# Will this change to a Trainium2 kernel pass its check?

The kernel runs 3 model parts in a row (gemma, jetmoe, whisper) on the 8 cores of one Trainium2 chip. It is written with Tile and Bass and kept as a source tree under src/, which a build step joins into one file. The check builds it, runs it in the instruction-level simulator with the race detector on, and compares the outputs with a reference. The source before the change passes.

## The change

~~~diff
--- a/src/common/norms.py
+++ b/src/common/norms.py
@@ -12,8 +12,8 @@
         accum_out=scratch[:, 0:1],
     )
     power(nc, out, scratch[:, 0:1], minus_half)
-def share_row(k, column, row, rows, exchange):
-    ps = k.psum("row", [1, P])
+def share_row(k, column, row, rows, exchange, turn=0):
+    ps = k.psum("row", [1, P], turn=turn)
     product(k.nc, ps[:], column, k.c.ident32[:])
     written = take(k.nc, ACT, row, ps[:])
     exchange.gather_rows(rows, row)
--- a/src/gemma/body.py
+++ b/src/gemma/body.py
@@ -57,15 +57,16 @@
     play(k, order, STAGES, steps)
 def projection_and_norm(k):
     order = """
-        share:0:y a3 o1 a3* o1* load_up warm:4:4 residual:0 share:1:y o2 input:0 share:0:x o2* share:2:y residual:1 o3
-        input:1 share:1:x o3* share:3:y warm:4:4 residual:2
+        share:0:y a3 o1 a3* o1* load_up share:1:y warm:4:6 residual:0 o2 input:0 share:0:x o2* residual:1 o3 share:2:y
+        input:1 share:1:x o3*
     """
     play(k, order, STAGES, k.steps)
 def first_units(k):
     k.hidden_tiles()
     steps = tokens(k, s=mlp_scale) | {f"u{t}": gate_up(k, 0, t, t) for t in range(NT)}
     order = """
-        u0 input:2 share:2:x u0 residual:3 u0 s0 input:3 share:3:x load_second u1 s0* u0* u1 s1 u1 s1* u1* u2 u2 u2 s2
+        u0 share:3:y residual:2 u0 input:2 share:2:x residual:3 u0 s0 input:3 share:3:x load_second u1 s0* u0* u1 s1 u1
+        s1* u1* u2 u2 u2 s2
     """
     play(k, order, STAGES, steps)
     load_gate_up(k, 2, None)
--- a/src/gemma/oproj.py
+++ b/src/gemma/oproj.py
@@ -16,7 +16,7 @@
         k.ex.gather(k.shares[t][:], mine(k, t, n))
         return
     at = 32 * t
-    k.last_row = share_row(k, mine(k, t, n), k.row[at : at + 1, :], k.rows[at : at + 8, :], k.ex)
+    k.last_row = share_row(k, mine(k, t, n), k.row[at : at + 1, :], k.rows[at : at + 8, :], k.ex, t)
 def mean_share(k, values, total):
     square_sum(k.nc, values, total, k.junk[:, 0 : values.shape[1]], ROOT_D)
 def output_projection(k, t):
--- a/src/gemma/plan.py
+++ b/src/gemma/plan.py
@@ -25,7 +25,7 @@
 )
 BANKS = dict(
     xT=(0, 1, 6), rot=7, k=2, v=3, q=(4, 5), scores=6, pT=1, mix=7,
-    gain_a=3, row=5, y=(2, 3), sum_y=0, x1T=0, r2=6,
+    gain_a=3, row=(5, 1, 1, 1), y=(2, 3), sum_y=0, x1T=0, r2=6,
     gate=(4, 2), up=(5, 3),
     gate_pipe=(0, 2, 4), up_pipe=(1, 3, 5),
     y2=(0, 1, 2, 3, 4, 5), sum_y2=7,
~~~

## Review

The change touches src/gemma/body.py, oproj.py, plan.py and src/common/norms.py: it moves share and residual steps and gives the row tile of PSUM a bank per turn. In what order do the steps and stages in src/gemma/body.py run?

~~~text
$ cat -n src/gemma/body.py | sed -n '1,80p'
1	from src.common.exchange import open_exchange
2	from src.common.hw import ACT, DVE, P
3	from src.common.order import play, run
4	from src.common.products import keep_warm
5	from src.common.vectors import one_plus
6	from src.gemma.attention import attend
7	from src.gemma.config import KD, NT
8	from src.gemma.down import down, finish, make_gain, send_x1
9	from src.gemma.loads import (
10	    load_attention, load_down, load_first_up, load_gate_up, load_owned_gain,
11	)
12	from src.gemma.mlp import gate_up, gate_up_pipeline
13	from src.gemma.oproj import make_gains, mlp_input, mlp_scale, output_projection, residual, share
14	from src.gemma.qkv import (
15	    input_scale, input_stats, load_tables, make_mask, project_k, project_q, project_v, rotary_tables, rotate_k,
16	    transpose_x,
17	)
18	def x_on_dve(k, t):
19	    transpose_x(k, t, range(3), DVE)
20	def x_on_both(k, t):
21	    transpose_x(k, t, (0, 1), DVE)
22	    transpose_x(k, t, (2,), ACT)
23	def load_up(k):
24	    load_first_up(k, k.projected)
25	def load_second_group(k):
26	    load_gate_up(k, 1, k.last_x1T)
27	STAGES = dict(
28	    warm=keep_warm, x=x_on_dve, xx=x_on_both, stats=input_stats, scale=input_scale, rotate=rotate_k,
29	    gains=make_gains, load_up=load_up, share=share, residual=residual, input=mlp_input,
30	    load_second=load_second_group,
31	)
32	def tokens(k, **stages):
33	    return {f"{name}{t}": stage(k, t) for name, stage in stages.items() for t in range(NT)}
34	def prologue(k):
35	    received = [*k.k_raw, *k.v, *k.mixT, k.rows, *k.shares, *k.h_main, *k.h_rest]
36	    k.ex = open_exchange(k, received, 24, 6, "a")
37	    load_attention(k)
38	    k.program.rank(DVE)
39	    k.c.make_ones()
40	    load_tables(k)
41	    k.program.rank(ACT)
42	    k.c.make_zeros()
43	    keep_warm(k, 9, 7)
44	    k.c.make_identity()
45	    make_mask(k)
46	    k.ga = one_plus(k, "mid", "ga", k.ga_raw[:], [P, KD])
47	    k.c.make_identity32()
48	    play(k, "x:0 stats:0 warm:4:4 xx:1 stats:1 scale:0", STAGES)
49	def attention(k):
50	    k.steps = steps = tokens(k, q=project_q, a=attend, o=output_projection)
51	    for u in range(2):
52	        steps |= {f"k{u}": project_k(k, u), f"v{u}": project_v(k, u), f"rot{u}": rotary_tables(k, u)}
53	    order = """
54	        k0* v0* xx:2 xx:3 stats:2 stats:3 rot0 k1* rot0* rotate:0 scale:1 v1* rot1
55	        q0* rot1* q1 a0 q1* a0 q2 a1 a0* rotate:1 q2* a1 q3 q3 gains a1* a2 q3* o0 a2 a3 o0* a2*
56	    """
57	    play(k, order, STAGES, steps)
58	def projection_and_norm(k):
59	    order = """
60	        share:0:y a3 o1 a3* o1* load_up warm:4:4 residual:0 share:1:y o2 input:0 share:0:x o2* share:2:y residual:1 o3
61	        input:1 share:1:x o3* share:3:y warm:4:4 residual:2
62	    """
63	    play(k, order, STAGES, k.steps)
64	def first_units(k):
65	    k.hidden_tiles()
66	    steps = tokens(k, s=mlp_scale) | {f"u{t}": gate_up(k, 0, t, t) for t in range(NT)}
67	    order = """
68	        u0 input:2 share:2:x u0 residual:3 u0 s0 input:3 share:3:x load_second u1 s0* u0* u1 s1 u1 s1* u1* u2 u2 u2 s2
69	    """
70	    play(k, order, STAGES, steps)
71	    load_gate_up(k, 2, None)
72	    load_down(k)
73	    load_owned_gain(k)
74	    play(k, "u3 s2* u2* u3 s3 u3 s3* u3*", STAGES, steps)
75	    k.ex.settle()
76	    k.free("w0", "mix")
77	def other_units(k, between):
78	    for n in range(NT, 3 * NT):
79	        g, t = divmod(n, NT)
80	        gate_up_pipeline(k, g, t, n)
~~~

Lines 58-74 of src/gemma/body.py give the two orders: the change lifts share:1:y before residual:0 and puts share:3:y and residual:2 behind the first step of u0. Which tiles and reads do share, residual, mlp_input and output_projection hold?

~~~text
$ cat -n src/gemma/oproj.py | sed -n '1,58p'
1	import concourse.bass as bass
2	from src.common.hw import ALU, BF16, DVE, P
3	from src.common.norms import rsqrt_of_parts, rsqrt_of_rows, share_row, square_sum
4	from src.common.products import accumulate, combine, scaled_sum, take_blocks, take_scaled, transpose_all
5	from src.common.vectors import TokenRow, feature_blocks, one_plus, spread
6	from src.gemma.config import COLS, EPS, ROOT_D
7	def make_gains(k):
8	    k.g_a2 = one_plus(k, "mid", "g_a2", spread(k, k.g2_raw[:], "gain_a")[:], [P, COLS])
9	    k.gm = one_plus(k, "mid", "gm", k.gm_raw[:], [P, 2])
10	    k.gr = one_plus(k, "mid", "gr", k.gr_raw[:], [16, 2])
11	def mine(k, t, n):
12	    at = 6 + "yx".index(n)
13	    return k.r[t][:, at : at + 1]
14	def share(k, t, n):
15	    if n == "x":
16	        k.ex.gather(k.shares[t][:], mine(k, t, n))
17	        return
18	    at = 32 * t
19	    k.last_row = share_row(k, mine(k, t, n), k.row[at : at + 1, :], k.rows[at : at + 8, :], k.ex)
20	def mean_share(k, values, total):
21	    square_sum(k.nc, values, total, k.junk[:, 0 : values.shape[1]], ROOT_D)
22	def output_projection(k, t):
23	    y = k.psum("y", [P, COLS], turn=t)
24	    pairs = [(k.mixT[t][:, i // 2, i % 2, :], k.wo[:, i, :]) for i in range(16)]
25	    accumulate(k.nc, y[:], pairs[:8], stop=False)
26	    yield
27	    k.projected = accumulate(k.nc, y[:], pairs[8:], start=False)
28	    mean_share(k, y[:], mine(k, t, "y"))
29	    combine(k.nc, k.yg[t][:], y[:], k.g_a2[:], ALU.mult)
30	def scale(k, t, n):
31	    if n == "y":
32	        return rsqrt_of_rows(k, "sum_y", k.rows, slice(32 * t, 32 * t + 8), k.r[t][:, 0:2], EPS)
33	    r = k.r[t][:, 2:3]
34	    rsqrt_of_parts(k.nc, r, k.shares[t][:, :, 0], EPS, k.added[t][:], k.c.minus_half[:])
35	    return r
36	def residual(k, t):
37	    r = scale(k, t, "y")
38	    scaled_sum(k.nc, k.x1[:, t, :], k.yg[t][:], r, k.x[t][:, bass.ds(k.program.rank(DVE) * COLS, COLS)])
39	    mean_share(k, k.x1[:, t, :], mine(k, t, "x"))
40	def mlp_input(k, t):
41	    nc, ident = k.nc, k.c.ident[:]
42	    main, rest = feature_blocks(k.x1[:, t, 0:256], 2), feature_blocks(k.x1[:, t, 256:288], 2)
43	    ps = k.psum("x1T", [P, 4, P], BF16)
44	    transpose_all(nc, ident, [(ps[:, j, :], main[:, j, :]) for j in range(2)])
45	    transpose_all(nc, ident, [(ps[0:16, 2 + j, :], rest[:, j, :]) for j in range(2)])
46	    a, b = k.x1T[t]
47	    take_blocks(nc, DVE, a, ps[:, 0:2, :], k.gm)
48	    k.ex.everyone(k.h_main[t][:].rearrange("p (R j) q -> p R j q", j=2), a[:], "R p j q -> S p R j q")
49	    for j in range(2):
50	        k.last_x1T = take_scaled(nc, DVE, b[:, j, :], ps[0:16, 2 + j, :], k.gr[:, j : j + 1])
51	    k.ex.gather_in_turn(k.h_rest[t][:], b[:])
52	def mlp_scale(k, t):
53	    row, r = TokenRow(k, "r2", [k.diag[:, n, :] for n in range(2)]), scale(k, t, "x")
54	    row.diagonal(r)
55	    row.remainder(r)
56	    yield
57	    row.spread()
58	    row.keep(k.r2[:, t, :], DVE)
~~~

In src/gemma/body.py, line 36 opens one exchange for k.rows, k.shares and other received tiles with the numbers 24 and 6. How does src/common/exchange.py order gathers, assign semaphores and count receipts?

~~~text
$ cat -n src/common/exchange.py | sed -n '1,80p'
1	from concourse.kernels.custom_comms import collective
2	from src.common.hw import ALL, ALU, N_CORES, POOL
3	from src.common.topology import arms, increments_to_root
4	RING = 34
5	def open_exchange(k, outs, sends, lanes, stream, patient=True):
6	    program = k.program
7	    n = sends + lanes if program.exchanges else RING
8	    assert sends + lanes <= RING
9	    program.exchanges += 1
10	    block = k.tc.collective(replica_groups=ALL, shared_outs=[o[:] for o in outs], sems=n, stream=stream)
11	    return Exchange(k.tc, block, n - sends - lanes, sends, patient)
12	class Exchange:
13	    def __init__(self, tc, block, spare, sends, patient):
14	        self.tc, self.block, self.patient = tc, block, patient
15	        self.cc = block.__enter__()
16	        slots = list(self.cc.sems)[spare:]
17	        self.arrivals, self.lanes = slots[:sends], slots[sends:]
18	        self.unread = []
19	    def _begin(self, tracked):
20	        lane = None
21	        if tracked:
22	            lane = self.lanes.pop(0)
23	            self.lanes.append(lane)
24	            while self.patient and any(u[0] is lane for u in self.unread):
25	                self._settle_oldest()
26	        return self.arrivals.pop(0), lane
27	    def _sent(self, lane=None, count=0, srcs=()):
28	        if lane is not None:
29	            self.unread.append((lane, count, list(srcs)))
30	        if self.block is not None:
31	            self.block.__exit__(None, None, None)
32	            self.block = None
33	    def meet(self, *outs):
34	        self.cc.wait_entry_barrier(synchronizes=[o[:] for o in outs])
35	        self._sent()
36	    def everyone(self, dst, src, repeat=None, tracked=True, later=False, **pattern):
37	        arrived, lane = self._begin(tracked)
38	        if repeat is not None:
39	            pattern["repeat"] = repeat
40	        inc = self.cc.remote_dma_broadcast_einops(dst, src, remote_sem=arrived, local_sem=lane, **pattern)
41	        self._sent(lane, self.tc.nc.gpsimd.remote_dma_broadcast_local_sem_inc, [src])
42	        if later:
43	            return arrived, inc, dst
44	        self.arrive((arrived, inc, dst))
45	    def gather(self, dst, src):
46	        self.everyone(dst, src, _pattern("R p -> S p R", src))
47	    def gather_rows(self, dst, src):
48	        self.everyone(dst, src, _pattern("R p -> S (R p)", src))
49	    def gather_in_turn(self, dst, src):
50	        self.everyone(dst, src, _pattern("R i -> S (i R)", src))
51	    def scatter(self, dst, src, **how):
52	        return self.everyone(dst, src, rearrange=_pattern("R (S i) -> S i R", src), **how)
53	    def scatter_rows(self, dst, src, **how):
54	        sizes = dict(i=src.shape[0] // N_CORES)
55	        return self.everyone(dst, src, rearrange=_pattern("R (S i) -> S (R i)", src), sizes=sizes, **how)
56	    def scatter_blocks(self, dst, src, **how):
57	        i, blocks = src.shape[0] // N_CORES, src.rearrange("p (c f) -> p c f", c=N_CORES)
58	        return self.everyone(dst, blocks, rearrange="R (S i) c f -> S (c i) R f", sizes=dict(i=i), **how)
59	    def arrive(self, arrival):
60	        slot, inc, dst = arrival
61	        self.cc.wait_inc(slot, inc, acquire=[dst])
62	    def pair(self, moves):
63	        arrived, lane = self._begin(True)
64	        share = 16 // len(moves(0))
65	        for core in arms(self.tc, [POOL]):
66	            self.cc.remote_dma_fused(
67	                [
68	                    core.transfer(core.rank ^ flip, range(n * share, (n + 1) * share), pieces, arrived)
69	                    for n, (flip, pieces) in enumerate(moves(core.rank % 2))
70	                ],
71	                local_sem=lane,
72	            )
73	        every = [piece for parity in range(2) for _, pieces in moves(parity) for piece in pieces]
74	        self._sent(lane, 16, [src for _, src in every])
75	        self.cc.wait_inc(arrived, 16, acquire=[dst for dst, _ in every])
76	    def to_root(self, parts):
77	        arrivals = [self._begin(False)[0] for _ in parts]
78	        for core in arms(self.tc, [POOL]):
79	            for arrived, (slot, src, landing) in zip(arrivals, parts):
80	                if core.rank:
~~~

The change rewrites the row entry of BANKS in src/gemma/plan.py from bank 5 to banks 5, 1, 1, 1. Which other PSUM tiles name bank 1 or bank 5 there?

~~~text
$ cat -n src/gemma/plan.py | sed -n '1,32p'
1	from src.common.arena import SLOT, area
2	REGIONS = dict(
3	    late=area("A", 0, 4416),
4	    rows=area("B"),
5	    mid=area("C"),
6	    x=area("D0"),
7	    xT=area("D1"),
8	    w_in=area("D2"),
9	    mix=area("D3"),
10	    wo=area("E"),
11	    h2=area("F"),
12	    wr=area("G"),
13	    w0=area("H0"),
14	    w1=area("H1"),
15	    w2=area("H2"),
16	    w_down=area("D0 D1 D2", 0, 41472),
17	    x1_own=area("D2", 15872, 2304),
18	    hid=area("E"),
19	    sums=area("C", 2 * SLOT, 1152),
20	    pair=area("H2", 0, 2304),
21	    got=area("F"),
22	    parts=area("G"),
23	    own=area("D0", 0, 4608),
24	    next=area("H2", 4736, 18432),
25	)
26	BANKS = dict(
27	    xT=(0, 1, 6), rot=7, k=2, v=3, q=(4, 5), scores=6, pT=1, mix=7,
28	    gain_a=3, row=5, y=(2, 3), sum_y=0, x1T=0, r2=6,
29	    gate=(4, 2), up=(5, 3),
30	    gate_pipe=(0, 2, 4), up_pipe=(1, 3, 5),
31	    y2=(0, 1, 2, 3, 4, 5), sum_y2=7,
32	)
~~~

The new call k.psum with turn in share_row draws on a tuple of banks. How does src/common/arena.py choose a bank from a tuple, and what does it do about a tile that still lies there?

~~~text
$ cat -n src/common/arena.py | sed -n '1,77p'
1	from math import prod
2	from src.common.hw import BANK, BF16, BYTES, F32
3	SBUF_BYTES = 212832
4	GRAIN = 32
5	SLOT = 8192
6	AREAS = dict(
7	    constants=2080,
8	    A=4576,
9	    B=3840,
10	    C=17984,
11	    D0=18432,
12	    D1=18432,
13	    D2=18432,
14	    D3=18432,
15	    E=9216,
16	    F=18432,
17	    G=9216,
18	    H0=24576,
19	    H1=24576,
20	    H2=24576,
21	)
22	def area(names, at=0, size=None):
23	    order, names = list(AREAS), names.split()
24	    first = order.index(names[0])
25	    assert order[first : first + len(names)] == names, names
26	    whole = sum(AREAS[name] for name in names)
27	    size = whole - at if size is None else size
28	    assert at + size <= whole, (names, at, size)
29	    return sum(AREAS[name] for name in order[:first]) + at, size
30	assert sum(AREAS.values()) <= SBUF_BYTES
31	class Arena:
32	    def __init__(self, sbuf, psum):
33	        self.sbuf, self.psum = sbuf, psum
34	        self.live = []
35	        self.held = {}
36	        self.banks = 0
37	    def place(self, owner, lo, hi, name, shape, dtype):
38	        for a, b, other, tile in self.live:
39	            assert hi <= a or b <= lo, f"{owner} {name} [{lo}, {hi}) would land on {other} {tile} [{a}, {b})"
40	        self.live.append((lo, hi, owner, name))
41	        return self.sbuf.tile(list(shape), dtype, name=f"{owner[0]}_{name}", offset=lo)
42	    def release(self, owner):
43	        self.live = [one for one in self.live if one[2] != owner]
44	    def bank(self, bank, shape, dtype, name):
45	        n = -(-prod(shape[1:]) * BYTES[dtype] // BANK)
46	        taken = self.held.keys() & set(range(bank, bank + n))
47	        assert not taken, f"{name} on banks {taken}, which {self.held} hold"
48	        self.banks += 1
49	        return self.psum.tile(list(shape), dtype, name=f"{name}_{self.banks}", offset=bank * BANK)
50	class Map:
51	    def __init__(self, arena, layer, regions, banks=()):
52	        self.arena, self.layer, self.regions, self.banks = arena, layer, regions, dict(banks)
53	        self.used = dict.fromkeys(regions, 0)
54	    def tile(self, region, name, shape, dtype=BF16):
55	        (base, size), at = self.regions[region], self.used[region]
56	        n = (prod(shape[1:]) * BYTES[dtype] + GRAIN - 1) // GRAIN * GRAIN
57	        assert at + n <= size, f"{self.layer} {region} is full at {name}: {at} + {n} > {size}"
58	        self.used[region] = at + n
59	        return self.arena.place((self.layer, region), base + at, base + at + n, name, shape, dtype)
60	    def free(self, *regions):
61	        for region in regions:
62	            self.used[region] = 0
63	            self.arena.release((self.layer, region))
64	    def close(self):
65	        self.free(*self.regions)
66	        self.let_go()
67	    def hold(self, banks, shape, dtype=F32):
68	        tiles = [self.arena.bank(bank, shape, dtype, f"{self.layer}_held") for bank in banks]
69	        self.arena.held |= dict.fromkeys(banks, self.layer)
70	        return tiles
71	    def let_go(self, *banks):
72	        for bank in banks or [bank for bank, layer in self.arena.held.items() if layer == self.layer]:
73	            del self.arena.held[bank]
74	    def bank(self, use, shape, dtype=F32, turn=0):
75	        banks = self.banks[use] if isinstance(use, str) else use
76	        bank = banks if isinstance(banks, int) else banks[turn % len(banks)]
77	        return self.arena.bank(bank, shape, dtype, f"{self.layer}_{use if isinstance(use, str) else 'bank'}")
~~~

Lines 74-77 of src/common/arena.py pick banks[turn % len(banks)], so row turns 1-3 lie in bank 1, and line 27 of src/gemma/plan.py puts pT there too. Still open are sum_y and x1T in bank 0, and the moved warm. What bank does keep_warm take?

~~~text
$ cat -n src/common/products.py | sed -n '1,54p'
1	from src.common.constants import ZEROS
2	from src.common.hw import ACT, AF, ALU, BF16, DVE, P, engine
3	def accumulate(nc, out, pairs, start=True, stop=True, **how):
4	    pairs = list(pairs)
5	    for n, (lhsT, rhs) in enumerate(pairs):
6	        last = nc.tensor.matmul(out, lhsT, rhs, start=start and n == 0, stop=stop and n == len(pairs) - 1, **how)
7	    return last
8	def product(nc, out, lhsT, rhs, **how):
9	    return accumulate(nc, out, [(lhsT, rhs)], **how)
10	def transpose_all(nc, ident, moves):
11	    for dst, src in moves:
12	        last = nc.tensor.transpose(dst, src, ident)
13	    return last
14	def take(nc, which, dst, src):
15	    if which == ACT:
16	        return nc.scalar.copy(out=dst, in_=src)
17	    return engine(nc, which).tensor_copy(dst, src)
18	def take_scaled(nc, which, dst, src, scale):
19	    if which == ACT:
20	        return nc.scalar.mul(dst, src, scale)
21	    return engine(nc, which).tensor_scalar_mul(dst, src, scale)
22	def take_shifted(nc, which, dst, src, bias, scale=None):
23	    if which == ACT:
24	        scale = 1.0 if scale is None else scale
25	        return nc.scalar.activation(out=dst, in_=src, func=AF.Identity, bias=bias, scale=scale)
26	    if scale is None:
27	        return nc.vector.tensor_scalar(out=dst, in0=src, scalar1=bias, scalar2=None, op0=ALU.add)
28	    return nc.vector.tensor_scalar(out=dst, in0=src, scalar1=scale, scalar2=bias, op0=ALU.mult, op1=ALU.add)
29	def take_blocks(nc, which, dst, src, gain, bias=None, wide=False):
30	    if wide:
31	        columns = gain.rearrange("p (j t) -> p j t", t=1).to_broadcast(list(src.shape))
32	        combine(nc, dst, src, columns, ALU.mult)
33	        return
34	    for j in range(src.shape[1]):
35	        if bias is None:
36	            take_scaled(nc, which, dst[:, j, :], src[:, j, :], gain[:, j : j + 1])
37	        else:
38	            take_shifted(nc, which, dst[:, j, :], src[:, j, :], bias[:, j : j + 1], gain[:, j : j + 1])
39	def combine(nc, dst, a, b, op):
40	    return nc.vector.tensor_tensor(out=dst, in0=a, in1=b, op=op)
41	def scaled_sum(nc, dst, a, scale, b, op=ALU.add, **more):
42	    return nc.vector.scalar_tensor_tensor(out=dst, in0=a, scalar=scale, in1=b, op0=ALU.mult, op1=op, **more)
43	def turned(k, use, srcs, turn=0):
44	    rows, cols = srcs[0].shape
45	    ps = k.psum(use, [cols, len(srcs), rows], BF16, turn)
46	    transpose_all(k.nc, k.c.ident[0:rows, 0:rows], [(ps[:, j, :], src) for j, src in enumerate(srcs)])
47	    return ps
48	def turn_into(k, dst, use, srcs, which=DVE, turn=0):
49	    return take(k.nc, which, dst, turned(k, use, srcs, turn)[:])
50	def keep_warm(k, n, bank=None, into=None):
51	    ps = into if into is not None else k.psum(bank, [P, 2 * ZEROS])
52	    out = ps[:, 0 : 2 * ZEROS].rearrange("p (a n) -> p a n", a=2)
53	    for _ in range(n):
54	        k.nc.tensor.matmul(out, k.c.zeros[:, 0:P], k.c.zero_columns(2 * ZEROS), start=True, stop=True)
~~~

Lines 19-44 of src/common/exchange.py give each send the next arrival semaphore, and each tracked send a lane in turn, and the order of sends is the same in both texts of the orders. In src/gemma/body.py line 66 makes u0 from gate_up(k, 0, 0, 0), and the new share:3:y stands behind its first step. What does each step of gate_up issue, and in which banks?

~~~text
$ cat -n src/gemma/mlp.py | sed -n '1,47p'
1	from src.common.hw import AF, ALU, P
2	from src.common.products import accumulate, combine
3	from src.common.sync import in_turn, section
4	from src.gemma.config import KD
5	NAMES = ("gate", "up")
6	def pairs(k, name, g, t, j):
7	    w, rest, f = k.w_main[f"w_{name}", g][j], k.w_rest[f"w_{name}"][g > 0], P * (3 * max(g - 1, 0) + j)
8	    main = [(w[:, kk, :], k.h_main[t][:, kk, :]) for kk in range(16)]
9	    return main + [(rest[:, kk, f : f + P], k.h_rest[t][:, kk, :]) for kk in range(KD - 16)]
10	def evacuation(k, ps, g, t, n):
11	    nc, b, h = k.nc, k.gu[n % 2], k.hid[t, g]
12	    r2 = k.r2[:, t : t + 1, :].to_broadcast([P, 3, P])
13	    return (
14	        lambda: combine(nc, b["gate"][:], ps["gate"][:], r2, ALU.mult),
15	        lambda: nc.scalar.activation(out=b["gelu"][:], in_=b["gate"][:], func=AF.Gelu_apprx_tanh),
16	        lambda: combine(nc, b["up"][:], ps["up"][:], r2, ALU.mult),
17	        lambda: combine(nc, h[:], b["gelu"][:], b["up"][:], ALU.mult),
18	    )
19	def gate_up(k, g, t, n):
20	    ps = {name: k.psum(name, [P, 3, P], turn=n) for name in NAMES}
21	    for j in range(3):
22	        for name in NAMES:
23	            accumulate(k.nc, ps[name][:, j, :], pairs(k, name, g, t, j))
24	        yield
25	    for step in evacuation(k, ps, g, t, n):
26	        step()
27	def gate_up_pipeline(k, g, t, n):
28	    nc = k.nc
29	    ps = {name: k.psum(name + "_pipe", [P, 3, P], turn=n) for name in NAMES}
30	    b, h = k.gu[n % 2], k.hid[t, g]
31	    pe, dve, act = k.sems.engines("pe", "dve", "act")
32	    scale_gate, gelu, scale_up, multiply = evacuation(k, ps, g, t, n)
33	    with section(k.tc, f"gate_up{n}") as done:
34	        done(pe, 2, *(k.w_all[f"w_{name}", g] for name in NAMES), *(rest[1] for rest in k.w_rest.values()), k.h_main[t], k.h_rest[t])
35	        done(dve, 1, ps["gate"])
36	        done(dve, 2, ps["up"], k.r2)
37	        done(act, 1, b["gate"])
38	        done(dve, 3, b["gelu"], b["up"], h)
39	        for name in NAMES:
40	            for j in range(3):
41	                last = accumulate(nc, ps[name][:, j, :], pairs(k, name, g, t, j))
42	            last.then_inc(pe, 1)
43	        in_turn(pe, [(nc.vector, scale_gate, dve)])
44	        in_turn(dve, [(nc.scalar, gelu, act)])
45	        in_turn(pe, [(nc.vector, scale_up, dve)], first=1)
46	        nc.vector.wait_ge(act, 1)
47	        in_turn(dve, [(nc.vector, multiply, dve)], first=1)
~~~

The orders in src/gemma/body.py lines 59-69 use names, colons and stars. How does play in src/common/order.py turn them into program order, and do the moved names still resolve in first_units, where steps is a new dict?

~~~text
$ cat -n src/common/order.py | sed -n '1,34p'
1	def run(steps, count=None):
2	    while count is None or count > 0:
3	        try:
4	            next(steps)
5	        except StopIteration:
6	            return
7	        if count is not None:
8	            count -= 1
9	def play(k, order, stages, steps=(), background=None):
10	    for word in order.split():
11	        name, *args = word.rstrip("*-").split(":")
12	        if name in steps:
13	            run(steps[name], None if word.endswith("*") else 1)
14	        elif background is not None and name in background.units:
15	            background.unit(name, load=not word.endswith("-"))
16	        else:
17	            stages[name](k, *(int(arg) if arg.isdigit() else arg for arg in args))
18	class Background:
19	    def __init__(self, stream, units, reads):
20	        self.stream, self.units, self.reads = stream, units, reads
21	        self.evacuate, self.pending, self.last = None, None, None
22	        self.loads, self.rate = [], 1
23	    def unit(self, name, load=True):
24	        assert self.pending not in self.reads(name), (self.pending, name)
25	        last, evacuate = self.units.pop(name)()
26	        self.settle()
27	        self.evacuate, self.pending, self.last = evacuate, name, last or self.last
28	        if self.loads and load:
29	            self.stream.behind(self.loads[: self.rate], self.last)
30	            del self.loads[: self.rate]
31	    def settle(self):
32	        if self.evacuate:
33	            self.evacuate()
34	        self.evacuate, self.pending = None, None
~~~

src/common/order.py lines 9-17 issue words in text order. Bank 1 now serves row turns 1-3 and pT, and bank 6 serves the first warm and scores. When does attend issue its last pT and scores reads relative to the words share:1:y and warm:4:6?

~~~text
$ cat -n src/gemma/attention.py | sed -n '1,32p'
1	from src.common.hw import ACT, AF, P
2	from src.common.products import accumulate, take, turn_into
3	from src.common.softmax import divide, exponentials, masked_row_max
4	from src.gemma.config import CAP, SCORE
5	def attend(k, t):
6	    nc = k.nc
7	    first = max(t - 2, 0)
8	    keys = list(range(first, t + 1))
9	    n = P * len(keys)
10	    s = k.psum("scores", [P, n])
11	    for u in sorted({j // 2 for j in keys}):
12	        mine = [j for j in keys if j // 2 == u]
13	        lo, hi = mine[0], mine[-1] + 1
14	        cols = slice(P * (lo % 2), P * (lo % 2) + P * (hi - lo))
15	        out = s[:, P * (lo - first) : P * (hi - first)]
16	        accumulate(nc, out, [(k.qT[t][:, h, :], k.kT[u][:, h, cols]) for h in range(2)])
17	    b = k.att[t % 2]
18	    th, p, st = b["th"][:, 0:n], b["p"][:, 0:n], b["st"]
19	    nc.scalar.activation(out=th, in_=s[:], func=AF.Tanh, scale=SCORE)
20	    mask = k.mask[:, 3 - len(keys) :, :].rearrange("p a b -> p (a b)")
21	    masked_row_max(nc, th, mask, st, CAP)
22	    exponentials(nc, p, th, st, -1.0)
23	    divide(nc, p, st)
24	    yield
25	    pT = b["pT"][:, 0 : len(keys), :]
26	    turn_into(k, pT, "pT", [p[:, P * i : P * i + P] for i in range(len(keys))])
27	    yield
28	    mix = k.psum("mix", [P, 2, P])
29	    for h in range(2):
30	        accumulate(nc, mix[:, h, :], [(k.v[j // 2][:, h, j % 2, :], pT[:, i, :]) for i, j in enumerate(keys)])
31	    take(nc, ACT, k.mix[t][:], mix[:])
32	    k.ex.gather(k.mixT[t][:], k.mix[t][:])
~~~

Row turns 1-3 share bank 1 in src/common/arena.py's psum.tile at a fixed offset. What in docs tells how a tile placed at an offset waits for an older tile in the same bytes, and when that one is released?

~~~text
$ grep -rnE 'overlap|release' docs
(library or docs, not printed)
~~~

The docs grep pointed to docs/trainium-docs/programming-models/02-tile.md line 48 for tiles placed by offset. Does a tile at an offset, such as row in bank 1 or warm in bank 6, wait for older tiles there?

~~~text
$ cat -n docs/trainium-docs/programming-models/02-tile.md | sed -n '44,94p'
(library or docs, not printed)
~~~

Line 48 of 02-tile.md answers that a first write waits for last use of earlier tiles there. Does the check confirm that the changed kernel passes?

## Verdict

1. The change lifts share:1:y before residual:0, delays share:2:y behind o3's first step, puts share:3:y and residual:2 behind u0's first step, moves one warm to bank 6, drops another, and puts row turns 1-3 in bank 1.
2. Order: play issues the words as written (order.py 9-17). Each y share precedes its residual; each o*, which writes its column, precedes its share.
3. Weightiest risk, PSUM: u0 keeps banks 4 and 5 until u0*. Row 3 in bank 5 would wait for up, which waits behind it. plan.py's tuple gives bank 1 (arena.py 76). The pT copy there is issued at word a3, before share:1:y; 02-tile.md 48 makes the first write wait for it. y2 and y3 lie in 2 and 3; sum_y and x1T alternate in bank 0 as before.
4. Bank 6: scores is read before a3*, so before the warm; r2 comes later.
5. The share and input sends keep the sequence 0y, 1y, input 0, 0x, 2y, input 1, 1x, 3y, input 2, and the gather of a3* stays between 0y and 1y, so arrival slots and lanes (exchange.py 19-26) do not change.
6. The h_main and h_rest tiles that u0's products read come from the earlier word input:0, and no cycle is seen.
7. The lowering itself was not read; likely no hazard remains there.

Forecast: passes.

## The check

~~~text
tile_stack_gemma_jetmoe_whisper_b.py: 50 modules, 3151 lines
Relative error of output 0 in the simulator: 8.000e-03
Relative error of output 1 in the simulator: 9.049e-03
Relative error of output 2 in the simulator: 1.021e-02
1 passed
~~~

## What the pass rests on

The run passed, with relative errors of 8.000e-03, 9.049e-03 and 1.021e-02, as forecast. The safety likely rests on the bank of row turn 3, issued while u0 holds banks 4 and 5. Does the kernel fail when that one turn goes back to bank 5?

The bank 1 entry for row turn 3 keeps share:3:y apart from u0's up tile, which lies in bank 5 and stays in use until u0* evacuates it. With turn 3 in bank 5, the first write of the row waits for the last use of up. The remaining up products and the evacuation are issued after share:3:y under manual_schedule, and the evacuation also needs r2, so tile slot and instructions should wait on each other, likely at the build.

~~~diff
--- a/src/gemma/plan.py
+++ b/src/gemma/plan.py
@@ -25,7 +25,7 @@
 )
 BANKS = dict(
     xT=(0, 1, 6), rot=7, k=2, v=3, q=(4, 5), scores=6, pT=1, mix=7,
-    gain_a=3, row=(5, 1, 1, 1), y=(2, 3), sum_y=0, x1T=0, r2=6,
+    gain_a=3, row=(5, 1, 1, 5), y=(2, 3), sum_y=0, x1T=0, r2=6,
     gate=(4, 2), up=(5, 3),
     gate_pipe=(0, 2, 4), up_pipe=(1, 3, 5),
     y2=(0, 1, 2, 3, 4, 5), sum_y2=7,
~~~

Deadlock at the build is likely: Tile's scheduler should report the row tile of share:3:y waiting for the slot in bank 5 that u0's up tile holds, and the 8 cores should never run.

~~~text
tile_stack_gemma_jetmoe_whisper_b.py: 50 modules, 3151 lines
E   concourse.bass_interp.DeadlockException: Deadlock detected!
E   Tile gemma_row_52_2174 (needed by I-2175, InstMatmult from src/common/products.py:6) is waiting for a slot of tag 'offset=10240 bytes=2048 bufs=1 align_bytes=32' of pool 'psum' (bufs=1); all of that tag's slots are held by gemma_up_51_2137.
E   If the tiles on a line above must be live at the same time, raise bufs= for their tag or give some of them another tag.
E   If tiles on the same bytes must be live at the same time, give one of them other bytes, for example with offset= or a larger ring window.
Core 0 deadlocked waiting for tile slot gemma_row_52_2174 (space=PSUM, bytes=262144, tag=Some("offset=10240 bytes=2048 bufs=1 align_bytes=32_psum_98")) in I-2175
(cores stuck: [0]; every core's waits and its program are in check.log)
1 failed
~~~

## Why

In src/gemma/body.py the change issues share:3:y after u0's first step, while u0's up tile, in bank 5, still has products and its evacuation to come. The row tuple in src/gemma/plan.py puts turn 3 in bank 1, and the changed kernel passed. With that turn alone set back to bank 5, Tile's scheduler stopped at the build: gemma_row_52 waited for a slot held by gemma_up_51, whose remaining uses are issued behind it. The runs do not isolate the other edits: the bank 1 entries for turns 1 and 2, the two warm edits and the other moved words.

In these runs, a row tile in bank 5 between up's first products and its remaining uses failed, while row tiles issued before u0, as in the source before the change, or in bank 1 during u0, passed.

Read before the verdict: src/gemma/body.py:1-80, src/gemma/oproj.py:1-58, src/common/exchange.py:1-80, src/gemma/plan.py:1-32, src/common/arena.py:1-77, src/common/products.py:1-54, src/gemma/mlp.py:1-47, src/common/order.py:1-34, src/gemma/attention.py:1-32, docs/trainium-docs/programming-models/02-tile.md:44-94.
